# Will this change to a Trainium2 kernel pass its check?

The kernel runs 3 model parts in a row (unet, mamba780, pythia1b) on the 8 cores of one Trainium2 chip. It is written with Tile and Bass and kept as a source tree under src/, which a build step joins into one file. The check builds it, runs it in the instruction-level simulator with the race detector on, and compares the outputs with a reference. The source before the change passes.

## The change

~~~diff
--- a/src/mamba/project.py
+++ b/src/mamba/project.py
@@ -84,14 +84,13 @@
     a.wait_ge(k.dve, 26)
     a.activation(s.gate24[:], s.gate24[:], FN.Silu).then_inc(k.act, 1)
     silu(2)
-    ahead(k, FN.Exp, 2).then_inc(k.act, 1)
 def project(k, loads, rows):
     s = k.s
     x = [getattr(s, f"xf{n}")[:] for n in range(5)]
     with exchange.opened(k, [rows[0], s.bcall[:]], 2) as cc:
         exchange.piece(cc, 0, rows)
         done = {(k.pe, 24): [*x, s.sel5[:], s.wu[:], s.wz[:], s.wdb[:], s.dtap[:], s.btap[:], s.ones[:], s.identf[:], s.u[:], s.ub[:], s.sq[:], s.rt[:], s.xg[:], *k.whole(*range(8))],
-                (k.act, 15): [s.bcl[:]], (k.act, 20): [*x, s.spare[:], s.act3[:], s.gate24[:], s.dtv[:], s.sq[:], s.rbc[:], s.dtc[:], s.mhalf[:], *k.whole(0, 2, 7)],
+                (k.act, 15): [s.bcl[:]], (k.act, 19): [*x, s.spare[:], s.act3[:], s.gate24[:], s.dtv[:], s.sq[:], s.rbc[:], s.dtc[:], s.mhalf[:], *k.whole(0, 2, 7)],
                 (k.dve, 26): [*x, s.xg[:], s.gamf[:], s.u[:], s.ub[:], s.rem[:], s.run[:], s.parts[:], s.hi[:], s.rt[:], s.rbc[:], s.gate24[:], s.ones96[:], s.dtc[:], *k.whole(0, 4, 5, 6, 7)],
                 (k.pool, 1): [s.rt[:], s.mhalf[:]]}
         with k.tc.tile_critical(name="mamba_project", done=done):
--- a/src/mamba/tail.py
+++ b/src/mamba/tail.py
@@ -1,4 +1,5 @@
 from src.common import stream
+from src.common.tables import ahead
 from src.common.turn import turn
 from src.common.types import FN, OP
 from src.common.vectors import G_O
@@ -8,7 +9,7 @@
     nc, s = k.nc, k.s
     t, v, a = nc.tensor, nc.vector, nc.scalar
     every = [s.parts[:], s.pexp[:], s.act3[:], s.vdt[:], s.dtt[:], s.g24[:], s.ex24[:], s.m24[:], s.q24[:], s.ones[:], s.ident[:]]
-    done = {(k.pe, 8): [*every, s.bcall[:], s.nsel[:], s.negmask[:], s.dtv[:], s.identf[:], *k.whole(0, 2, 4, 5, 6)], (k.act, 1): [s.ex24[:], *k.whole(4)],
+    done = {(k.pe, 8): [*every, s.bcall[:], s.nsel[:], s.negmask[:], s.dtv[:], s.identf[:], *k.whole(0, 2, 4, 5, 6)], (k.act, 1): [s.ex24[:], s.spare[:], s.mhalf[:], *k.whole(4)],
             (k.dve, 11): [s.mg24[:]], (k.dve, 13): [*every, s.sel[:], s.w24[:], s.gate24[:], s.skipv[:], s.vm[:], s.ss24[:], *k.whole(0, 2, 5, 6)]}
     with k.tc.tile_critical(name="mamba_tail", done=done):
         stream.issue(k, done, loads, depth=4)
@@ -38,6 +39,7 @@
         for n in range(3):
             m = t.matmul(k.bank(6, 1, TAIL, 32), lhsT=s.ones[:, 0:1], rhs=s.q24[:, n, :], start=n == 0, stop=n == 2)
         m.then_inc(k.pe, 1)
+        ahead(k, FN.Exp, 2)
         a.wait_ge(k.pe, 1)
         a.activation(s.ex24[:], k.bank(4, 128, 3 * N), FN.Exp).then_inc(k.act, 1)
         v.tensor_tensor(s.pexp[:], s.parts[0:96, CUT:T].unsqueeze(1).broadcast_to([96, HEADS, TAIL]), s.sel[0:96, :, 0:TAIL], OP.mult).then_inc(k.dve, 1)
--- a/src/pythia/heads.py
+++ b/src/pythia/heads.py
@@ -40,7 +40,7 @@
     turn(k, k.bank(5, 128, B), s.pp[:, 0:S])
     t.wait_ge(k.dve, 11)
     t.matmul(k.bank(5, 128, B, 32), lhsT=s.ones[0:B, :], rhs=s.dg[:], start=True, stop=True).then_inc(k.pe, 1)
-    t.wait_ge(k.dve, 12)
+    t.wait_ge(k.dve, 13)
     for b in range(B):
         for e in range(2):
             m = t.matmul(k.bank(6, 128, 1, B * e + b), lhsT=s.val[:, b, 128 * e : 128 * e + 128], rhs=s.ptk[:, b : b + 1], start=True, stop=True)
@@ -74,12 +74,13 @@
     v.tensor_scalar(s.pp[:, 0 : S + 1], s.pex[:], s.sm[:, 2:3], None, OP.mult).then_inc(k.dve, 1)
     v.wait_ge(k.dve, 10)
     v.tensor_scalar(s.dg[:], s.ident[0:B, 0:B], s.pp[:, S : S + 1], None, OP.mult).then_inc(k.dve, 1)
+    v.wait_ge(k.pe, 7)
+    biased(s.up[:], 7, 0, UP, bu)
     v.wait_ge(k.pe, 8)
     v.tensor_copy(s.ptk[:], k.bank(5, 128, B)).then_inc(k.dve, 1)
     v.tensor_tensor(s.mixf[:], s.qkv[:, 4:6, :], k.bank(5, 128, B, 32).unsqueeze(1).broadcast_to([128, 2, B]), OP.mult).then_inc(k.dve, 1)
-    biased(s.up[:], 7, 0, UP, bu)
     v.wait_ge(k.pe, 9)
-    v.wait_ge(k.dve, 13)
+    v.wait_ge(k.dve, 14)
     v.tensor_tensor(s.mixk[:], s.mixf[:], k.bank(6, 128, 2 * B).rearrange("p (e b) -> p e b", b=B), OP.add).then_inc(k.dve, 1)
 def heads(k):
     nc, s = k.nc, k.s
@@ -94,6 +95,6 @@
         nc.scalar.wait_ge(k.dve, 8)
         nc.scalar.activation(s.pex[:], k.bank(6, B, S + 1), FN.Exp, bias=s.sm[:, 0:1], accum_out=s.sm[:, 1:2]).then_inc(k.act, 1)
         ahead(k, FN.Gelu_apprx_tanh)
-        nc.scalar.wait_ge(k.dve, 14)
+        nc.scalar.wait_ge(k.dve, 12)
         nc.scalar.activation(s.hid[:], s.up[:], FN.Gelu_apprx_tanh).then_inc(k.act, 1)
 
--- a/src/schedule.py
+++ b/src/schedule.py
@@ -33,11 +33,11 @@
 def mamba(k):
     m_pr.project(k, p_loads.hidden(k), proj.rows(k))
     m_in.local_moves(k)
+    gates.gate(k, 0)
     m_tail.tail(k, p_loads.head(k))
     m_out.send_tail(k)
-    gates.gate(k, 0)
+    gates.gate(k, 1)
     p_in.receive(k, m_out.tail)
-    gates.gate(k, 1)
     gates.gate(k, 2)
     gates.grams(k)
 def pythia(k):
~~~

## Review

The diff moves ahead(k, FN.Exp, 2) from src/mamba/project.py into src/mamba/tail.py, adds s.spare and s.mhalf to the done map of the tail, reorders the gates in src/schedule.py and renumbers DVE waits in src/pythia/heads.py. From the tail hunk: which waits and increments stand around the moved activation, and which tiles does each engine touch in the tail?

~~~text
$ cat -n src/mamba/tail.py | sed -n '1,75p'
1	from src.common import stream
2	from src.common.turn import turn
3	from src.common.types import FN, OP
4	from src.common.vectors import G_O
5	from src.mamba.config import CUT, HEADS, T, TAIL
6	N = HEADS * TAIL
7	def tail(k, loads):
8	    nc, s = k.nc, k.s
9	    t, v, a = nc.tensor, nc.vector, nc.scalar
10	    every = [s.parts[:], s.pexp[:], s.act3[:], s.vdt[:], s.dtt[:], s.g24[:], s.ex24[:], s.m24[:], s.q24[:], s.ones[:], s.ident[:]]
11	    done = {(k.pe, 8): [*every, s.bcall[:], s.nsel[:], s.negmask[:], s.dtv[:], s.identf[:], *k.whole(0, 2, 4, 5, 6)], (k.act, 1): [s.ex24[:], *k.whole(4)],
12	            (k.dve, 11): [s.mg24[:]], (k.dve, 13): [*every, s.sel[:], s.w24[:], s.gate24[:], s.skipv[:], s.vm[:], s.ss24[:], *k.whole(0, 2, 5, 6)]}
13	    with k.tc.tile_critical(name="mamba_tail", done=done):
14	        stream.issue(k, done, loads, depth=4)
15	        t.wait_ge(k.dve, 1)
16	        for b in range(3):
17	            out = k.bank(4, 128, N, N * b).rearrange("p (h t) -> p h t", h=HEADS)
18	            t.matmul(out, lhsT=s.ones[0:96, :], rhs=s.pexp[:], start=True, stop=False)
19	            m = t.matmul(out, lhsT=s.parts[:, 128 * b : 128 * b + 128], rhs=s.nsel[:].unsqueeze(2).broadcast_to([128, HEADS, TAIL]), start=False, stop=b < 2)
20	        t.matmul(out, lhsT=s.ident[:], rhs=s.negmask[:, 128 - TAIL : 128].unsqueeze(1).broadcast_to([128, HEADS, TAIL]), start=False, stop=True).then_inc(k.pe, 1)
21	        for b in range(3):
22	            m = turn(k, k.bank(6, 128, HEADS, 8 * b), s.dtv[0:HEADS, 128 * b : 128 * b + 128])
23	        m.then_inc(k.pe, 1)
24	        for b in range(3):
25	            for q in range(4):
26	                m = t.matmul(k.bank(3, 128, TAIL, TAIL * b), lhsT=s.bcall[:, q, 128 * b : 128 * b + 128], rhs=s.bcall[:, 4 + q, CUT:T], start=q == 0, stop=q == 3)
27	        m.then_inc(k.pe, 1)
28	        for b in range(3):
29	            for n in range(3):
30	                m = turn(k, k.bank(b, 128, 128, 128 * n), s.act3[:, n, 128 * b : 128 * b + 128])
31	            m.then_inc(k.pe, 1)
32	        t.wait_ge(k.dve, 8)
33	        for h in range(HEADS):
34	            for b in range(3):
35	                m = t.matmul(k.bank(5, 128, TAIL, TAIL * (h // 2))[64 * (h % 2) : 64 * (h % 2) + 64], lhsT=s.vdt[:, b, 64 * h : 64 * h + 64], rhs=s.m24[:, b, h, :], start=b == 0, stop=b == 2)
36	        m.then_inc(k.pe, 1)
37	        t.wait_ge(k.dve, 12)
38	        for n in range(3):
39	            m = t.matmul(k.bank(6, 1, TAIL, 32), lhsT=s.ones[:, 0:1], rhs=s.q24[:, n, :], start=n == 0, stop=n == 2)
40	        m.then_inc(k.pe, 1)
41	        a.wait_ge(k.pe, 1)
42	        a.activation(s.ex24[:], k.bank(4, 128, 3 * N), FN.Exp).then_inc(k.act, 1)
43	        v.tensor_tensor(s.pexp[:], s.parts[0:96, CUT:T].unsqueeze(1).broadcast_to([96, HEADS, TAIL]), s.sel[0:96, :, 0:TAIL], OP.mult).then_inc(k.dve, 1)
44	        v.wait_ge(k.pe, 2)
45	        v.tensor_copy(s.dtt[:], k.bank(6, 128, 24).rearrange("p (b h) -> p b h", h=8)[:, :, 0:HEADS]).then_inc(k.dve, 1)
46	        v.wait_ge(k.pe, 3)
47	        v.tensor_copy(s.g24[:], k.bank(3, 128, 3 * TAIL)).then_inc(k.dve, 1)
48	        v.wait_ge(k.dve, 2)
49	        for b in range(3):
50	            v.wait_ge(k.pe, 4 + b)
51	            v.tensor_tensor(s.vdt[:, b, :].rearrange("p (h e) -> p h e", h=HEADS), k.bank(b, 128, T).rearrange("p (h e) -> p h e", h=HEADS),
52	                            s.dtt[:, b, :].unsqueeze(2).broadcast_to([128, HEADS, 64]), OP.mult).then_inc(k.dve, 1)
53	        v.tensor_tensor(s.w24[:], s.act3[:, :, CUT:T], s.skipv[:].unsqueeze(2).broadcast_to([128, 3, TAIL]), OP.mult).then_inc(k.dve, 1)
54	        v.wait_ge(k.act, 1)
55	        v.wait_ge(k.dve, 3)
56	        v.tensor_tensor(s.m24[:], s.ex24[:], s.g24[:].unsqueeze(2).broadcast_to([128, 3, HEADS, TAIL]), OP.mult).then_inc(k.dve, 1)
57	        v.wait_ge(k.pe, 7)
58	        v.wait_ge(k.dve, 7)
59	        v.tensor_tensor(s.w24[:], s.w24[:], k.bank(5, 128, 3 * TAIL).rearrange("p (n t) -> p n t", n=3), OP.add).then_inc(k.dve, 1)
60	        v.wait_ge(k.dve, 9)
61	        v.tensor_mul(s.w24[:], s.w24[:], s.gate24[:]).then_inc(k.dve, 1)
62	        v.wait_ge(k.dve, 10)
63	        v.tensor_tensor(s.mg24[:], s.w24[:], s.vm[:, G_O : G_O + 3].unsqueeze(2).broadcast_to([128, 3, TAIL]), OP.mult).then_inc(k.dve, 1)
64	        v.tensor_mul(s.q24[:], s.w24[:], s.w24[:]).then_inc(k.dve, 1)
65	        v.wait_ge(k.pe, 8)
66	        v.tensor_copy(s.ss24[:], k.bank(6, 1, TAIL, 32)).then_inc(k.dve, 1)
~~~

The tail shows ACT with one increment at src/mamba/tail.py:42 behind the wait on k.pe 1 at line 41, and the moved activation would stand before that wait. Following the name ahead and the tiles spare and mhalf from the diff: which lines in src/ place, write and read s.spare and s.mhalf, and which code calls or defines ahead?

~~~text
$ grep -rnE '\bspare\b|mhalf|\bahead\(|gates?\.gate\(|local_moves|send_tail|gate24' src
src/mamba/gates.py:17:    with k.tc.tile_critical(name="mamba_grams", done={(k.pe, 1): [s.bcall[:]], (k.act, 1): [s.gt[:], *k.whole(0)], (k.act, 2): [s.spare[:], s.mhalf[:]]}):
src/mamba/gates.py:24:        ahead(k, FN.Exp, 3).then_inc(k.act, 1)
src/mamba/intake.py:16:def local_moves(k):
src/mamba/output.py:6:def send_tail(k):
src/mamba/output.py:12:    done = {(k.pe, 2): [s.mg24all[:], s.ss24all[:], s.onesf[:], s.wmo[:]], (k.dve, 2): [s.y1t[:], s.r24[:], s.xres24[:], *k.whole(6, 7)], (k.pool, 1): [s.r24[:], s.mhalf[:]]}
src/mamba/output.py:26:    done = {(k.pool, 1): [s.r2[:], s.mhalf[:]], (k.dve, 2): [s.ssall[:], s.r2[:]]}
src/mamba/tail.py:12:            (k.dve, 11): [s.mg24[:]], (k.dve, 13): [*every, s.sel[:], s.w24[:], s.gate24[:], s.skipv[:], s.vm[:], s.ss24[:], *k.whole(0, 2, 5, 6)]}
src/mamba/tail.py:61:        v.tensor_mul(s.w24[:], s.w24[:], s.gate24[:]).then_inc(k.dve, 1)
src/mamba/project.py:69:    v.tensor_tensor(s.gate24[:], k.bank(5, 128, 3 * TAIL).rearrange("p (n t) -> p n t", n=3), s.rbc[:, CUT:T].unsqueeze(1).broadcast_to([128, 3, TAIL]), OP.mult).then_inc(k.dve, 1)
src/mamba/project.py:75:    ahead(k, FN.Softplus)
src/mamba/project.py:80:    ahead(k, FN.Silu, 1)
src/mamba/project.py:85:    a.activation(s.gate24[:], s.gate24[:], FN.Silu).then_inc(k.act, 1)
src/mamba/project.py:87:    ahead(k, FN.Exp, 2).then_inc(k.act, 1)
src/mamba/project.py:94:                (k.act, 15): [s.bcl[:]], (k.act, 20): [*x, s.spare[:], s.act3[:], s.gate24[:], s.dtv[:], s.sq[:], s.rbc[:], s.dtc[:], s.mhalf[:], *k.whole(0, 2, 7)],
src/mamba/project.py:95:                (k.dve, 26): [*x, s.xg[:], s.gamf[:], s.u[:], s.ub[:], s.rem[:], s.run[:], s.parts[:], s.hi[:], s.rt[:], s.rbc[:], s.gate24[:], s.ones96[:], s.dtc[:], *k.whole(0, 4, 5, 6, 7)],
src/mamba/project.py:96:                (k.pool, 1): [s.rt[:], s.mhalf[:]]}
src/mamba/plan.py:35:    ("gate24", "act", 40512, (128, 3, 24), F32),
src/pythia/intake.py:19:    done = {(k.pe, 1): [s.pn[:], s.ident[:], s.ones[:], *k.whole(6)], (k.dve, 10): [s.ha[:]], (k.dve, 14): [s.hm[:], *used, *k.whole(5)], (k.pool, 1): [s.lmv[:], s.mhalf[:]]}
src/pythia/heads.py:90:            (k.act, 2): [s.hid[:], s.up[:], s.pex[:], s.sm[:], s.spare[:], s.mhalf[:]]}
src/pythia/heads.py:96:        ahead(k, FN.Gelu_apprx_tanh)
src/schedule.py:35:    m_in.local_moves(k)
src/schedule.py:37:    m_out.send_tail(k)
src/schedule.py:38:    gates.gate(k, 0)
src/schedule.py:40:    gates.gate(k, 1)
src/schedule.py:41:    gates.gate(k, 2)
src/common/tables.py:1:def ahead(k, function, n=0):
src/common/tables.py:2:    return k.nc.scalar.activation(k.s.spare[:, n : n + 1], k.s.mhalf[:], function)
src/common/roots.py:3:    return k.nc.gpsimd.tensor_tensor(out, v, k.s.mhalf[0 : v.shape[0]].broadcast_to(list(v.shape)), OP.pow)
src/common/consts.py:9:    ("mhalf", "const", 1152, (128, 1), F32),
src/common/consts.py:10:    ("spare", "const", 1216, (128, 4), F32),
src/common/consts.py:36:    g.memset(s.mhalf[:], -0.5)
src/common/groupnorm.py:43:    return [s.nrm[:], s.uvec[:], s.ga[:], s.gb[:], s.mhalf[:], s.identf[:], s.epsc[:]]
src/unet/intake.py:23:        done = {(k.pe, 5): [s.xt[:], s.vrow_a[:]], (k.pe, 6): [s.ident[:], s.ones[:], *k.whole(5)], (k.act, 3): [s.x0a[:], s.x0b[:], s.x0q[:]], (k.act, 4): [s.hla[:]], (k.act, 5): [s.hlb[:], s.spare[:], *used], (k.dve, 12): [*used, *k.whole(6)], (k.pool, 1): used}
src/unet/intake.py:36:            ahead(k, FN.Silu)
src/unet/qkv.py:12:            (k.act, 3): [s.k1[:], s.vu[:], s.spare[:], s.mhalf[:], *k.whole(0)],
src/unet/qkv.py:22:        ahead(k, FN.Exp)
~~~

The grep showed the mamba_grams region ending its own ahead in column 3 of s.spare at src/mamba/gates.py:24, and ahead at src/common/tables.py:1-2 writing s.spare and reading s.mhalf. The schedule hunk moves gates.gate(k, 0) before the tail and gates.gate(k, 1) before p_in.receive. Following gates.gate from there: which tiles and banks does one gate read and write, and on which engines and semaphores?

~~~text
$ cat -n src/mamba/gates.py | sed -n '1,40p'
1	from src.common.tables import ahead
2	from src.common.types import FN
3	from src.mamba.config import CHUNKS, ORDER, PAIRS, T
4	def gate(k, n):
5	    nc, s = k.nc, k.s
6	    done = {(k.pe, 1): [s.wz[:], s.xg[:]], (k.dve, 1): [s.rbc[:], *k.whole(2)], (k.act, 1): [s.gate[:], s.wtmp[:]]}
7	    with k.tc.tile_critical(name=f"mamba_gate{n}", done=done):
8	        for i, c in enumerate(ORDER):
9	            m = nc.tensor.matmul(k.bank(2 + n % 2, 128, T), lhsT=s.wz[:, c, 128 * n : 128 * n + 128], rhs=s.xg[:, c, :], start=i == 0, stop=i == CHUNKS - 1)
10	        m.then_inc(k.pe, 1)
11	        nc.vector.wait_ge(k.pe, 1)
12	        nc.vector.tensor_mul(s.wtmp[:], k.bank(2 + n % 2, 128, T), s.rbc[:]).then_inc(k.dve, 1)
13	        nc.scalar.wait_ge(k.dve, 1)
14	        nc.scalar.activation(s.gate[:, n, :], s.wtmp[:], FN.Silu).then_inc(k.act, 1)
15	def grams(k):
16	    nc, s = k.nc, k.s
17	    with k.tc.tile_critical(name="mamba_grams", done={(k.pe, 1): [s.bcall[:]], (k.act, 1): [s.gt[:], *k.whole(0)], (k.act, 2): [s.spare[:], s.mhalf[:]]}):
18	        for b, at, n in PAIRS:
19	            for q in range(4):
20	                m = nc.tensor.matmul(k.bank(0, 128, n, at), lhsT=s.bcall[:, q, 128 * b : 128 * b + 128], rhs=s.bcall[:, 4 + q, T - n : T], start=q == 0, stop=q == 3)
21	        m.then_inc(k.pe, 1)
22	        nc.scalar.wait_ge(k.pe, 1)
23	        nc.scalar.copy(s.gt[:], k.bank(0, 128, 768)).then_inc(k.act, 1)
24	        ahead(k, FN.Exp, 3).then_inc(k.act, 1)
~~~

The same grep showed src/mamba/plan.py:35 placing gate24 at 40512 with the shape (128, 3, 24) in F32. Moving gates.gate(k, 0) ahead of the tail could let the memory of the gate overlap a tile that the tail still uses. Following plan.py from that line: which byte offsets hold the tiles of the gate, the tail and project?

~~~text
$ cat -n src/mamba/plan.py | sed -n '1,75p'
1	from src.common.types import BF, F32
2	TENSORS = [
3	    ("wz", "w_mamba", 0, (128, 12, 384), BF),
4	    ("wmo", "w_mamba", 9216, (128, 24, 192), BF),
5	    ("wu", "w_mamba", 18432, (128, 12, 384), BF),
6	    ("wdt", "w_mamba", 33024, (128, 12, 6), BF),
7	    ("wdb", "w_mamba", 33184, (128, 12, 128), BF),
8	    *[(f"xf{n}", "late", 2560 + 1536 * n, (128, 2, 384), BF) for n in range(5)],
9	    ("mgall0", "late", 0, (128, 8, 384), BF),
10	    ("mgall1", "late", 6144, (128, 8, 384), BF),
11	    ("mgall2", "w_mamba", 0, (128, 8, 384), BF),
12	    ("xg", "act", 0, (128, 12, 384), BF),
13	    ("sel5", "w_unet", 15616, (26, 5, 128), BF),
14	    ("act3", "act", 10752, (128, 3, 384), BF),
15	    ("bcall", "w_unet", 4096, (32, 8, 384), BF),
16	    ("gate", "act", 14592, (128, 3, 384), BF),
17	    ("rbc", "act", 16896, (128, 384), F32),
18	    ("parts", "act", 18432, (128, 384), BF),
19	    ("vdt", "act", 19200, (128, 3, 384), BF),
20	    ("gt", "act", 21504, (128, 768), BF),
21	    *[(f"mloc{n}", "act", 23040 + 768 * n, (128, 384), BF) for n in range(3)],
22	    ("xres", "act", 25344, (128, 3, 192), BF),
23	    *[(f"y1_{n}", "act", 26496 + 384 * n, (128, 192), BF) for n in range(3)],
24	    ("u", "act", 27648, (128, 3, 400), BF),
25	    ("ub", "act", 30048, (128, 400), BF),
26	    ("bcl", "act", 30848, (32, 384), BF),
27	    ("sq", "act", 31648, (128, 4, 384), BF),
28	    ("dtv", "act", 34720, (96, 384), F32),
29	    ("run", "act", 36256, (96, 384), F32),
30	    ("rem", "act", 37792, (96, 384), F32),
31	    ("hi", "act", 39328, (96, 384), BF),
32	    ("rt", "act", 40096, (128, 8), F32),
33	    ("dtt", "act", 40128, (128, 3, 6), F32),
34	    ("pexp", "act", 40224, (96, 6, 24), BF),
35	    ("gate24", "act", 40512, (128, 3, 24), F32),
36	    ("xres24", "late", 10240, (24, 192), BF),
37	    ("ones96", "late", 10624, (96, 384), F32),
38	    ("g24", "act", 27648, (128, 3, 24), BF),
39	    ("ex24", "act", 27808, (128, 3, 6, 24), BF),
40	    ("m24", "act", 28672, (128, 3, 6, 24), BF),
41	    ("w24", "act", 29536, (128, 3, 24), F32),
42	    ("q24", "act", 29824, (128, 3, 24), BF),
43	    ("mg24", "act", 29984, (128, 3, 24), BF),
44	    ("ss24", "act", 30144, (1, 24), F32),
45	    ("mg24all", "act", 30240, (128, 8, 72), BF),
46	    ("ss24all", "act", 31392, (8, 24), F32),
47	    ("y1t", "act", 31488, (24, 192), BF),
48	    ("r24", "act", 31872, (24, 2), F32),
49	    ("dx", "act", 27648, (128, 2, 768), BF),
50	    ("mm", "act", 30720, (128, 2, 768), BF),
51	    ("wtmp", "act", 33792, (128, 384), F32),
52	    ("msq", "act", 35328, (128, 384), BF),
53	    ("ssrow", "act", 36096, (128, 9), F32),
54	    ("ssall", "const", 9504, (128, 8, 9), F32),
55	    ("r2", "act", 36160, (128, 6), F32),
56	]
~~~

gates.py:12 writes s.wtmp. plan.py:51 puts wtmp at act 33792 with 384 F32 columns, so it ends at 33792 + 1536 = 35328; plan.py:28 puts dtv at 34720, inside that range, and tail.py:22 reads dtv after the moved gate 0. The hazards are dtv overwritten, banks 2 and 3, the spare column and the heads.py counts. Which code turns the TENSORS tables into tiles and ends their lives?

~~~text
$ grep -rnE 'TENSORS|whole\(self|def whole|def bank|alloc_|__getattr__|\.tile\(|tile_pool|release|dtv|wtmp' src
src/main.py:23:    s = arena.place(nc, [consts.TENSORS, vectors.TENSORS, unet_plan.TENSORS, mamba_plan.TENSORS, pythia_plan.TENSORS])
src/mamba/gates.py:6:    done = {(k.pe, 1): [s.wz[:], s.xg[:]], (k.dve, 1): [s.rbc[:], *k.whole(2)], (k.act, 1): [s.gate[:], s.wtmp[:]]}
src/mamba/gates.py:12:        nc.vector.tensor_mul(s.wtmp[:], k.bank(2 + n % 2, 128, T), s.rbc[:]).then_inc(k.dve, 1)
src/mamba/gates.py:14:        nc.scalar.activation(s.gate[:, n, :], s.wtmp[:], FN.Silu).then_inc(k.act, 1)
src/mamba/tail.py:11:    done = {(k.pe, 8): [*every, s.bcall[:], s.nsel[:], s.negmask[:], s.dtv[:], s.identf[:], *k.whole(0, 2, 4, 5, 6)], (k.act, 1): [s.ex24[:], *k.whole(4)],
src/mamba/tail.py:22:            m = turn(k, k.bank(6, 128, HEADS, 8 * b), s.dtv[0:HEADS, 128 * b : 128 * b + 128])
src/mamba/project.py:94:                (k.act, 15): [s.bcl[:]], (k.act, 20): [*x, s.spare[:], s.act3[:], s.gate24[:], s.dtv[:], s.sq[:], s.rbc[:], s.dtc[:], s.mhalf[:], *k.whole(0, 2, 7)],
src/mamba/plan.py:2:TENSORS = [
src/mamba/plan.py:28:    ("dtv", "act", 34720, (96, 384), F32),
src/mamba/plan.py:51:    ("wtmp", "act", 33792, (128, 384), F32),
src/mamba/steps.py:12:    k.nc.scalar.activation(k.s.dtv[:], k.s.rem[:], FN.Softplus, bias=k.s.dtc[:, 0:1]).then_inc(k.act, 1)
src/mamba/steps.py:16:    v.tensor_scalar(s.rem[:], s.dtv[:], s.dtc[:, 4:5], None, OP.mult).then_inc(k.dve, 1)
src/mamba/ssd.py:42:        a.activation(s.msq[:], s.wtmp[:], FN.Square).then_inc(k.act, 1)
src/mamba/ssd.py:56:        v.scalar_tensor_tensor(s.wtmp[:], s.act3[:, n, :], s.skipv[:, n : n + 1], k.bank(4 + n % 2, 128, T), OP.mult, OP.add).then_inc(k.dve, 1)
src/mamba/ssd.py:58:        v.tensor_mul(s.wtmp[:], s.wtmp[:], s.gate[:, n, :]).then_inc(k.dve, 1)
src/mamba/ssd.py:60:        v.tensor_scalar(getattr(s, f"mloc{n}")[:], s.wtmp[:], s.vm[:, G_O + n : G_O + n + 1], None, OP.mult).then_inc(k.dve, 1)
src/mamba/ssd.py:69:        inner = [s.dx[:], s.mm[:], s.wtmp[:], s.msq[:]]
src/pythia/plan.py:2:TENSORS = [
src/common/kit.py:6:        self.pe, self.act, self.dve, self.pool = (tc.alloc_semaphore(n) for n in ("pe", "act", "dve", "pool"))
src/common/kit.py:7:        self.ring = [tc.alloc_semaphore(f"load{n}") for n in range(16)]
src/common/kit.py:8:        self.small = [tc.alloc_semaphore(f"small{n}") for n in range(9)]
src/common/kit.py:15:    def bank(self, b, rows=128, cols=512, at=0):
src/common/kit.py:18:    def whole(self, *numbers):
src/common/arena.py:19:    nc.alloc_sbuf_tensor("slab_head", [P, 8], F32)
src/common/arena.py:21:    nc.alloc_sbuf_tensor("slab", [P, (TOTAL + 128) // 4], F32)
src/common/arena.py:26:        setattr(s, name, nc.alloc_sbuf_tensor_at(name, list(shape), dtype, offset=base + start + offset))
src/common/arena.py:28:def banks(nc):
src/common/arena.py:31:        pair = nc.alloc_psum_tensor(f"bank{b}", [P, 1024], F32)
src/common/arena.py:33:    return out + [(nc.alloc_psum_tensor(f"bank{b}", [P, 512], F32), 0) for b in range(4, 8)]
src/common/consts.py:2:TENSORS = [
src/common/vectors.py:3:TENSORS = [
src/unet/plan.py:2:TENSORS = [
~~~

Tiles come from src/common/arena.py, where line 26 places each name at base + start + offset with no life limit in the printed lines. Following arena.place from that grep: do dtv and wtmp, both in region act, get one common start, and does any code there check an overlap?

~~~text
$ cat -n src/common/arena.py | sed -n '1,40p'
1	from types import SimpleNamespace
2	from src.common.types import BF, F32, P
3	TOTAL = 212480
4	ZONES = {
5	    "w_unet": (0, 34560),
6	    "w_mamba": (34560, 36256),
7	    "w_pythia": (70816, 77824),
8	    "late": (148640, 12288),
9	    "const": (160928, 10752),
10	    "act": (171680, 40800),
11	}
12	SIZE = {BF: 2, F32: 4}
13	def width(shape, dtype):
14	    n = SIZE[dtype]
15	    for d in shape[1:]:
16	        n *= d
17	    return n
18	def place(nc, plans):
19	    nc.alloc_sbuf_tensor("slab_head", [P, 8], F32)
20	    base = nc.sbuf_base + (-nc.sbuf_base) % 128
21	    nc.alloc_sbuf_tensor("slab", [P, (TOTAL + 128) // 4], F32)
22	    s = SimpleNamespace()
23	    for name, zone, offset, shape, dtype in (row for plan in plans for row in plan):
24	        start, size = ZONES[zone]
25	        assert offset % 32 == 0 and offset + width(shape, dtype) <= size, (name, offset, width(shape, dtype), size)
26	        setattr(s, name, nc.alloc_sbuf_tensor_at(name, list(shape), dtype, offset=base + start + offset))
27	    return s
28	def banks(nc):
29	    out = []
30	    for b in (0, 2):
31	        pair = nc.alloc_psum_tensor(f"bank{b}", [P, 1024], F32)
32	        out += [(pair, 0), (pair, 512)]
33	    return out + [(nc.alloc_psum_tensor(f"bank{b}", [P, 512], F32), 0) for b in range(4, 8)]
~~~

The printed lines leave open who orders two accesses to the same bytes under different names. Following tile_critical from src/mamba/gates.py:7 and alloc_sbuf_tensor_at from src/common/arena.py:26: where in lib/ are the regions handled, and which message covers a read of bytes that another tensor wrote?

~~~text
$ grep -rnE 'def tile_critical|def alloc_sbuf_tensor_at|uninitialized|uninit|stale|another tensor|overwritten|owner|class .*[Rr]ace|overlap' lib/concourse
(library or docs, not printed)
~~~

arena.py:22-26 gives dtv and wtmp one common start for zone act and checks alignment and size but no overlap, so 34720 to 35328 is shared. The grep pointed to lib/concourse/tile_rust.pyi:849 for tile_critical without showing a message on ownership. Following alloc_sbuf_tensor_at and tile_critical: do the docs pages say whether overlapping addresses are ordered, and whether a read of bytes written through another tensor is reported?

~~~text
$ grep -rnE 'alloc_sbuf_tensor_at|tile_critical|another tensor|other tensor|unwritten|never written|clobber|same bytes|uninitiali' docs
(library or docs, not printed)
~~~

The grep pointed to docs/trainium-docs/programming-models/02-tile.md:154, which says that two tensors placed by alloc_sbuf_tensor_at on shared bytes under different names count as aliases, and that Tile orders accesses to them, at the edges of a body and in code that is in none, as it would overlapping accesses to a single tensor, even where the bytes differ. Whether a report follows was not shown. From that line: does the order follow the traced sequence, so that gate 0 writes wtmp before the tail reads dtv?

~~~text
$ cat -n docs/trainium-docs/programming-models/02-tile.md | sed -n '116,182p'
(library or docs, not printed)
~~~

Another open hazard is the renumbered DVE waits of the diff in src/pythia/heads.py. Following those hunks: which count does each of ptk, mixf, up and mixk give in the new order, and does any engine wait in a cycle?

~~~text
$ cat -n src/pythia/heads.py | sed -n '14,93p'
14	        for n in tiles:
15	            for c in range(CHUNKS):
16	                m = t.matmul(k.bank(7, 128, B, B * n), lhsT=s.pup[:, c, 128 * n : 128 * n + 128], rhs=s.hm[:, c, :], start=c == 0, stop=c == CHUNKS - 1)
17	        return m
18	    for n in range(4):
19	        m = columns(n)
20	    m.then_inc(k.pe, 1)
21	    for n in (4, 5):
22	        m = columns(n)
23	    m.then_inc(k.pe, 1)
24	    t.wait_ge(k.dve, 1)
25	    t.matmul(k.bank(5, 128, 2 * B).rearrange("p (n b) -> p n b", b=B), lhsT=s.pswap[:], rhs=s.qkv[:, 0:4:2, :], start=True, stop=True).then_inc(k.pe, 1)
26	    hidden(range(0, 4)).then_inc(k.pe, 1)
27	    t.wait_ge(k.dve, 4)
28	    for b in range(B):
29	        for e in range(2):
30	            m = t.matmul(k.bank(5, 128, 1, b), lhsT=s.kt[:, e, b, :], rhs=s.qb[:, e, b : b + 1], start=e == 0, stop=e == 1)
31	    m.then_inc(k.pe, 1)
32	    hidden(range(4, 6))
33	    t.wait_ge(k.dve, 6)
34	    for e in range(2):
35	        t.matmul(k.bank(6, B, 1, S), lhsT=s.prod[:, e, :], rhs=s.onesf[:, 0:1], start=e == 0, stop=e == 1)
36	    t.wait_ge(k.dve, 7)
37	    turn(k, k.bank(6, B, S), s.st[:]).then_inc(k.pe, 1)
38	    hidden(range(6, 8)).then_inc(k.pe, 1)
39	    t.wait_ge(k.dve, 10)
40	    turn(k, k.bank(5, 128, B), s.pp[:, 0:S])
41	    t.wait_ge(k.dve, 11)
42	    t.matmul(k.bank(5, 128, B, 32), lhsT=s.ones[0:B, :], rhs=s.dg[:], start=True, stop=True).then_inc(k.pe, 1)
43	    t.wait_ge(k.dve, 12)
44	    for b in range(B):
45	        for e in range(2):
46	            m = t.matmul(k.bank(6, 128, 1, B * e + b), lhsT=s.val[:, b, 128 * e : 128 * e + 128], rhs=s.ptk[:, b : b + 1], start=True, stop=True)
47	    m.then_inc(k.pe, 1)
48	def vector_engine(k):
49	    s, v = k.s, k.nc.vector
50	    bq, bu = COLS["b_q"][0], COLS["b_up"][0]
51	    cos, sin = (s.vp[:, COLS[n][0] : COLS[n][0] + 1] for n in ("cos", "sin"))
52	    turned = s.qkv[:, 0:4:2, :]
53	    def biased(dst, bank, n0, n, b0):
54	        src = k.bank(bank, 128, B * n, B * n0).rearrange("p (n b) -> p n b", b=B)
55	        v.tensor_tensor(dst, src, s.vp[:, b0 : b0 + n].unsqueeze(2).broadcast_to([128, n, B]), OP.add).then_inc(k.dve, 1)
56	    v.wait_ge(k.pe, 1)
57	    biased(s.qkv[:, 0:4, :], 6, 0, 4, bq)
58	    v.wait_ge(k.pe, 3)
59	    v.tensor_scalar(s.rtmp[:], k.bank(5, 128, 2 * B).rearrange("p (n b) -> p n b", b=B), sin, None, OP.mult).then_inc(k.dve, 1)
60	    v.wait_ge(k.dve, 2)
61	    v.scalar_tensor_tensor(turned, turned, cos, s.rtmp[:], OP.mult, OP.add).then_inc(k.dve, 1)
62	    v.wait_ge(k.dve, 3)
63	    v.tensor_scalar(s.qb[:], s.qkv[:, 0:2, :], SCALE, None, OP.mult).then_inc(k.dve, 1)
64	    v.scalar_tensor_tensor(s.prod[:], s.qkv[:, 0:2, :], SCALE, s.qkv[:, 2:4, :], OP.mult, OP.mult).then_inc(k.dve, 1)
65	    v.wait_ge(k.pe, 2)
66	    biased(s.qkv[:, 4:6, :], 4, 0, 2, bq + 4)
67	    v.wait_ge(k.pe, 5)
68	    v.tensor_copy(s.st[:], k.bank(5, 128, B)).then_inc(k.dve, 1)
69	    v.wait_ge(k.pe, 6)
70	    v.reduce_max(s.sm[:, 0:1], k.bank(6, B, S + 1), axis=X, negate=True).then_inc(k.dve, 1)
71	    v.wait_ge(k.act, 1)
72	    v.reciprocal(s.sm[:, 2:3], s.sm[:, 1:2]).then_inc(k.dve, 1)
73	    v.wait_ge(k.dve, 9)
74	    v.tensor_scalar(s.pp[:, 0 : S + 1], s.pex[:], s.sm[:, 2:3], None, OP.mult).then_inc(k.dve, 1)
75	    v.wait_ge(k.dve, 10)
76	    v.tensor_scalar(s.dg[:], s.ident[0:B, 0:B], s.pp[:, S : S + 1], None, OP.mult).then_inc(k.dve, 1)
77	    v.wait_ge(k.pe, 8)
78	    v.tensor_copy(s.ptk[:], k.bank(5, 128, B)).then_inc(k.dve, 1)
79	    v.tensor_tensor(s.mixf[:], s.qkv[:, 4:6, :], k.bank(5, 128, B, 32).unsqueeze(1).broadcast_to([128, 2, B]), OP.mult).then_inc(k.dve, 1)
80	    biased(s.up[:], 7, 0, UP, bu)
81	    v.wait_ge(k.pe, 9)
82	    v.wait_ge(k.dve, 13)
83	    v.tensor_tensor(s.mixk[:], s.mixf[:], k.bank(6, 128, 2 * B).rearrange("p (e b) -> p e b", b=B), OP.add).then_inc(k.dve, 1)
84	def heads(k):
85	    nc, s = k.nc, k.s
86	    inner = [s.qkv[:], s.qb[:], s.prod[:], s.st[:], s.pp[:], s.dg[:], s.ptk[:], s.ident[:]]
87	    done = {(k.pe, 3): [s.pq[:], s.pk[:], s.pv[:], s.ha[:]], (k.pe, 7): [s.pup[:], s.hm[:]],
88	            (k.pe, 9): [s.pswap[:], s.identf[:], s.ones[:], s.onesf[:], s.kt[:], s.val[:], *inner, *k.whole(5)],
89	            (k.dve, 15): [*inner, s.vp[:], s.rtmp[:], s.sm[:], s.pex[:], s.mixf[:], s.up[:], s.mixk[:], *k.whole(4, 5, 6, 7)],
90	            (k.act, 2): [s.hid[:], s.up[:], s.pex[:], s.sm[:], s.spare[:], s.mhalf[:]]}
91	    with k.tc.tile_critical(name="pythia_heads", done=done):
92	        tensor_engine(k)
93	        vector_engine(k)
~~~

By 02-tile.md:153-154, in a section with done= Tile holds a body instruction back until earlier work on its tensors is finished, and at the edges of the body it orders alloc_sbuf_tensor_at aliases as one tensor, so the tail's dtv read waits for gate 0. heads.py lines 57-83 give up 12, ptk 13, mixf 14, mixk 15 after the change, matching waits 13, 14 and 12. Still open from the shared dtv bytes: does any doc page say the simulator reports reading bytes another tensor wrote last?

~~~text
$ grep -rnE 'last wr(ote|itten)|bad read|(simulator|interpreter|CoreSim|MultiCoreSim).*(NaN|poison|alias|garbage|stale|undefined|unwritten|owner)|belongs to|reads? .*(different|another|other) (tensor|handle|name)' docs
(library or docs, not printed)
~~~

docs/trainium-docs/memories/02-psum.md:166-170 describes the simulator's model of PSUM; those lines do not show what SBUF does. The verdict between wrong values and bad read hangs on that for dtv. Which lines in lib/concourse name a simulator check on reads of memory that was unwritten or last written through a different tensor?

~~~text
$ grep -rnE 'potentially conflicting|last[_ ]writ|never been written|not been written|(read|reads|reading)[^.]{0,40}(unwritten|uninit)|track_(init|writes)|conflicting (tensor|write)|currently holds|different tensor' lib/concourse
(library or docs, not printed)
~~~

The last grep pointed to lib/concourse/bass_interp_rust.pyi:461-462: with check_uninitialized_reads at its default, True, reading unwritten bytes, or bytes that another tensor wrote last, raises. That answers the question left open between wrong values and a bad read for dtv. The question for the check: does the first dtv read in the tail raise once gate 0 has written wtmp?

## Verdict

1. The change runs gate 0 before the tail instead of after send_tail, moves the Exp table load and renumbers DVE waits in heads.py.
2. Memory: plan.py:51 puts wtmp at act 33792, 384 F32 columns, ending at 33792 + 1536 = 35328. plan.py:28 puts dtv at 34720. arena.py:24-26 gives both one zone start, so 34720 to 35328 is shared: 608 bytes, 152 dtv columns.
3. steps.py:12 writes dtv; tail.py:21-22 reads it on PE, partitions from 0, for three 128-column blocks. Previously gate 0 wrote wtmp (gates.py:12) after that read. Now it writes before it, over 128 partitions. The grep showed no later dtv write.
4. Tile orders accesses to alloc_sbuf_tensor_at aliases at section edges like overlapping accesses to one tensor (02-tile.md:153-154), so this is no race: the dtv read of the tail waits and then meets wtmp bytes in blocks 0 and 1.
5. With check_uninitialized_reads at its default, the simulator raises on a read of bytes that another tensor wrote last (bass_interp_rust.pyi:461-462), so a bad read weighs above wrong values.
6. heads.py: up 12, ptk 13, mixf 14, mixk 15 match the new waits; bank 7 is finished at k.pe 7 (line 38), and nothing before that waits on DVE 12. This hazard is closed.
7. The moved Exp load precedes tail.py:42 on ACT, whose increment covers spare and mhalf. This is closed on those lines. The full ACT count of project, 19, was not read and stays open.

Forecast: bad read.

## The check

~~~text
tile_stack_unet_mamba780_pythia1b.py: 41 modules, 1608 lines
E   concourse.bass_interp.WorkerFailure: Worker process crashed during simulation: 1 (exit code 1), 2 (exit code 1), 4 (exit code 1), 5 (exit code 1), 6 (exit code 1), 7 (exit code 1), 8 (exit code 1)
E   Worker 1 raised RuntimeError: Attempt to read data for sbuf tensor timed_kernel/dtv_211 (id: 125) accessed memory that's potentially conflicting with
E     - timed_kernel/wtmp_234 (debug: Some(OpDebugInfo(OpDebugInfoData { op_name: None, tensorizer_id: None, filename: Some("tile_stack_unet_mamba780_pythia1b.py"), lineno: Some(1427), bass_funcname: Some("common_arena__place"), kernel_name: Some("test_tile_stack_unet_mamba780_pythia1b:timed_kernel"), 
E    [len(self.mem_ids) = 193]
E   caused by RuntimeError: in instruction I-2053: OpDebugInfo(OpDebugInfoData { op_name: None, tensorizer_id: None, filename: Some("tile_stack_unet_mamba780_pythia1b.py"), lineno: Some(136), bass_funcname: Some("common_turn__turn"), kernel_name: Some("test_tile_stack_unet_mamba780_pythia1b:timed_kernel"), 
E   (The other workers' errors are in this exception's `raised`, and on stderr.)
1 failed
~~~

## Finding the cause

The run answered the question: worker 1 raised on reading dtv where wtmp had written, inside turn. One cure that keeps gate 0 early is to separate dtv and wtmp. src/mamba/plan.py:29 puts run at act 36256 with 384 F32 columns, exactly the width of wtmp. Which tensors of every plan lie in zone act, and do any others share 36256 to 37792?

~~~text
$ grep -rnE '"act", ' src
src/mamba/plan.py:12:    ("xg", "act", 0, (128, 12, 384), BF),
src/mamba/plan.py:14:    ("act3", "act", 10752, (128, 3, 384), BF),
src/mamba/plan.py:16:    ("gate", "act", 14592, (128, 3, 384), BF),
src/mamba/plan.py:17:    ("rbc", "act", 16896, (128, 384), F32),
src/mamba/plan.py:18:    ("parts", "act", 18432, (128, 384), BF),
src/mamba/plan.py:19:    ("vdt", "act", 19200, (128, 3, 384), BF),
src/mamba/plan.py:20:    ("gt", "act", 21504, (128, 768), BF),
src/mamba/plan.py:21:    *[(f"mloc{n}", "act", 23040 + 768 * n, (128, 384), BF) for n in range(3)],
src/mamba/plan.py:22:    ("xres", "act", 25344, (128, 3, 192), BF),
src/mamba/plan.py:23:    *[(f"y1_{n}", "act", 26496 + 384 * n, (128, 192), BF) for n in range(3)],
src/mamba/plan.py:24:    ("u", "act", 27648, (128, 3, 400), BF),
src/mamba/plan.py:25:    ("ub", "act", 30048, (128, 400), BF),
src/mamba/plan.py:26:    ("bcl", "act", 30848, (32, 384), BF),
src/mamba/plan.py:27:    ("sq", "act", 31648, (128, 4, 384), BF),
src/mamba/plan.py:28:    ("dtv", "act", 34720, (96, 384), F32),
src/mamba/plan.py:29:    ("run", "act", 36256, (96, 384), F32),
src/mamba/plan.py:30:    ("rem", "act", 37792, (96, 384), F32),
src/mamba/plan.py:31:    ("hi", "act", 39328, (96, 384), BF),
src/mamba/plan.py:32:    ("rt", "act", 40096, (128, 8), F32),
src/mamba/plan.py:33:    ("dtt", "act", 40128, (128, 3, 6), F32),
src/mamba/plan.py:34:    ("pexp", "act", 40224, (96, 6, 24), BF),
src/mamba/plan.py:35:    ("gate24", "act", 40512, (128, 3, 24), F32),
src/mamba/plan.py:38:    ("g24", "act", 27648, (128, 3, 24), BF),
src/mamba/plan.py:39:    ("ex24", "act", 27808, (128, 3, 6, 24), BF),
src/mamba/plan.py:40:    ("m24", "act", 28672, (128, 3, 6, 24), BF),
src/mamba/plan.py:41:    ("w24", "act", 29536, (128, 3, 24), F32),
src/mamba/plan.py:42:    ("q24", "act", 29824, (128, 3, 24), BF),
src/mamba/plan.py:43:    ("mg24", "act", 29984, (128, 3, 24), BF),
src/mamba/plan.py:44:    ("ss24", "act", 30144, (1, 24), F32),
src/mamba/plan.py:45:    ("mg24all", "act", 30240, (128, 8, 72), BF),
src/mamba/plan.py:46:    ("ss24all", "act", 31392, (8, 24), F32),
src/mamba/plan.py:47:    ("y1t", "act", 31488, (24, 192), BF),
src/mamba/plan.py:48:    ("r24", "act", 31872, (24, 2), F32),
src/mamba/plan.py:49:    ("dx", "act", 27648, (128, 2, 768), BF),
src/mamba/plan.py:50:    ("mm", "act", 30720, (128, 2, 768), BF),
src/mamba/plan.py:51:    ("wtmp", "act", 33792, (128, 384), F32),
src/mamba/plan.py:52:    ("msq", "act", 35328, (128, 384), BF),
src/mamba/plan.py:53:    ("ssrow", "act", 36096, (128, 9), F32),
src/mamba/plan.py:55:    ("r2", "act", 36160, (128, 6), F32),
src/pythia/plan.py:20:    ("pn", "act", 36288, (24, 1536), BF),
(66 lines in all)
~~~

The first listing covers placement; placement alone does not show how long run, rem and hi of src/mamba/plan.py:29-31 live. Following those names: which lines in src/ read or write s.run, s.rem and s.hi, and does any lie in a section after project, where wtmp would be written?

~~~text
$ grep -rnE 's\.(run|rem|hi|dtv|wtmp|msq)\b' src
src/mamba/gates.py:6:    done = {(k.pe, 1): [s.wz[:], s.xg[:]], (k.dve, 1): [s.rbc[:], *k.whole(2)], (k.act, 1): [s.gate[:], s.wtmp[:]]}
src/mamba/gates.py:12:        nc.vector.tensor_mul(s.wtmp[:], k.bank(2 + n % 2, 128, T), s.rbc[:]).then_inc(k.dve, 1)
src/mamba/gates.py:14:        nc.scalar.activation(s.gate[:, n, :], s.wtmp[:], FN.Silu).then_inc(k.act, 1)
src/mamba/tail.py:12:    done = {(k.pe, 8): [*every, s.bcall[:], s.nsel[:], s.negmask[:], s.dtv[:], s.identf[:], *k.whole(0, 2, 4, 5, 6)], (k.act, 1): [s.ex24[:], s.spare[:], s.mhalf[:], *k.whole(4)],
src/mamba/tail.py:23:            m = turn(k, k.bank(6, 128, HEADS, 8 * b), s.dtv[0:HEADS, 128 * b : 128 * b + 128])
src/mamba/project.py:63:    v.tensor_mul(s.rem[:], k.bank(6, 96, T), s.rbc[0:96]).then_inc(k.dve, 1)
src/mamba/project.py:93:                (k.act, 15): [s.bcl[:]], (k.act, 19): [*x, s.spare[:], s.act3[:], s.gate24[:], s.dtv[:], s.sq[:], s.rbc[:], s.dtc[:], s.mhalf[:], *k.whole(0, 2, 7)],
src/mamba/project.py:94:                (k.dve, 26): [*x, s.xg[:], s.gamf[:], s.u[:], s.ub[:], s.rem[:], s.run[:], s.parts[:], s.hi[:], s.rt[:], s.rbc[:], s.gate24[:], s.ones96[:], s.dtc[:], *k.whole(0, 4, 5, 6, 7)],
src/mamba/steps.py:12:    k.nc.scalar.activation(k.s.dtv[:], k.s.rem[:], FN.Softplus, bias=k.s.dtc[:, 0:1]).then_inc(k.act, 1)
src/mamba/steps.py:16:    v.tensor_scalar(s.rem[:], s.dtv[:], s.dtc[:, 4:5], None, OP.mult).then_inc(k.dve, 1)
src/mamba/steps.py:18:    v.tensor_tensor_scan(s.run[:], s.ones96[:], s.rem[:], 0.0, OP.mult, OP.add).then_inc(k.dve, 1)
src/mamba/steps.py:20:    v.tensor_copy(s.parts[0:96], s.run[:]).then_inc(k.dve, 1)
src/mamba/steps.py:22:    v.tensor_tensor(s.rem[:], s.run[:], s.parts[0:96], OP.subtract).then_inc(k.dve, 1)
src/mamba/steps.py:24:    v.tensor_copy(s.parts[32:64], s.rem[32:64]).then_inc(k.dve, 1)
src/mamba/steps.py:25:    v.tensor_copy(s.hi[64:96], s.rem[64:96]).then_inc(k.dve, 1)
src/mamba/steps.py:27:    v.tensor_tensor(s.parts[64:96], s.rem[64:96], s.hi[64:96], OP.subtract).then_inc(k.dve, 1)
src/mamba/ssd.py:28:            m = t.matmul(k.bank(6, 128, 1, 3 * a + tt), lhsT=s.msq[:, 128 * tt : 128 * tt + 128], rhs=s.ones[:, 0:1], start=True, stop=True)
src/mamba/ssd.py:42:        a.activation(s.msq[:], s.wtmp[:], FN.Square).then_inc(k.act, 1)
src/mamba/ssd.py:56:        v.scalar_tensor_tensor(s.wtmp[:], s.act3[:, n, :], s.skipv[:, n : n + 1], k.bank(4 + n % 2, 128, T), OP.mult, OP.add).then_inc(k.dve, 1)
src/mamba/ssd.py:58:        v.tensor_mul(s.wtmp[:], s.wtmp[:], s.gate[:, n, :]).then_inc(k.dve, 1)
src/mamba/ssd.py:60:        v.tensor_scalar(getattr(s, f"mloc{n}")[:], s.wtmp[:], s.vm[:, G_O + n : G_O + n + 1], None, OP.mult).then_inc(k.dve, 1)
src/mamba/ssd.py:69:        inner = [s.dx[:], s.mm[:], s.wtmp[:], s.msq[:]]
~~~

The listing showed pn of src/pythia/plan.py:20 at act 36288, so a wtmp at 36256 would cross pn, and steps.py:16-27 showed run, rem and hi in project steps, with no tail line naming them. A swap of dtv and run is the candidate. Following pn: which lines write and read s.pn, and is it a transfer target?

~~~text
$ grep -rnE 's\.pn\b|"pn"|m_out\.tail|\bpn\b' src
src/pythia/intake.py:18:    used = [s.yg[:], s.lst[:], s.lmv[:], s.pn[:], s.hwa[:], s.hwm[:], s.vp[:]]
src/pythia/intake.py:19:    done = {(k.pe, 1): [s.pn[:], s.ident[:], s.ones[:], *k.whole(6)], (k.dve, 10): [s.ha[:]], (k.dve, 14): [s.hm[:], *used, *k.whole(5)], (k.pool, 1): [s.lmv[:], s.mhalf[:]]}
src/pythia/intake.py:33:        v.tensor_scalar(s.pn[:], s.yg[:, 0:1536], s.lmv[:, 0:1], s.lmv[:, 3:4], OP.subtract, OP.mult).then_inc(k.dve, 1)
src/pythia/intake.py:37:            m = turn(k, k.bank(5, 128, B, B * c), s.pn[:, 128 * c : 128 * c + 128])
src/pythia/plan.py:20:    ("pn", "act", 36288, (24, 1536), BF),
src/schedule.py:40:    p_in.receive(k, m_out.tail)
~~~

The zone act listing stopped at 40 of 66 lines, after src/pythia/plan.py:20. The swap changes who shares bytes with dtv and run, so the rest of the table is needed. Following that file: which other pythia tensors lie in zone act, at which offsets and widths?

~~~text
$ grep -rnE '"act", ' src/pythia/plan.py
20:    ("pn", "act", 36288, (24, 1536), BF),
21:    ("hm", "act", 39360, (128, 16, 24), BF),
~~~

tail.py:23 reads dtv, and send_tail follows the tail in the changed schedule. Following pn: in which section of src/pythia/intake.py is pn, which would share bytes with a moved dtv, written?

~~~text
$ cat -n src/pythia/intake.py | sed -n '1,60p'
1	import concourse.bass as bass
2	from src.common import exchange, stream
3	from src.common.roots import inverse_root
4	from src.common.turn import turn
5	from src.common.types import OP
6	from src.common.vectors import COLS
7	from src.common.warm import busy
8	from src.pythia.config import B, EPS
9	def receive(k, make):
10	    s = k.s
11	    dst = s.yg[:, 0:1536].rearrange("b (r f) -> b r f", r=8)
12	    with exchange.opened(k, [dst], 1) as cc:
13	        make(k)
14	        exchange.gather(k, cc, [(dst, s.y1t[:], "R p f -> S p R f", None)])
15	def norm(k, loads):
16	    nc, s = k.nc, k.s
17	    v = nc.vector
18	    used = [s.yg[:], s.lst[:], s.lmv[:], s.pn[:], s.hwa[:], s.hwm[:], s.vp[:]]
19	    done = {(k.pe, 1): [s.pn[:], s.ident[:], s.ones[:], *k.whole(6)], (k.dve, 10): [s.ha[:]], (k.dve, 14): [s.hm[:], *used, *k.whole(5)], (k.pool, 1): [s.lmv[:], s.mhalf[:]]}
20	    with k.tc.tile_critical(name="pythia_norm", done=done):
21	        stream.issue(k, done, loads, [(k.dve, 1)])
22	        for c in range(3):
23	            v.bn_stats(s.lst[:, c, :], s.yg[:, 512 * c : 512 * c + 512]).then_inc(k.dve, 1)
24	        v.wait_ge(k.dve, 1)
25	        v.tensor_copy(s.lst[:, 3, :], s.lst[:, 0, :]).then_inc(k.dve, 1)
26	        v.wait_ge(k.dve, 4)
27	        v.bn_aggr(s.lmv[:, 0:2], s.lst[:]).then_inc(k.dve, 1)
28	        v.wait_ge(k.dve, 5)
29	        v.tensor_scalar(s.lmv[:, 2:3], s.lmv[:, 1:2], EPS, None, OP.add).then_inc(k.dve, 1)
30	        nc.gpsimd.wait_ge(k.dve, 6)
31	        inverse_root(k, s.lmv[:, 3:4], s.lmv[:, 2:3]).then_inc(k.pool, 1)
32	        v.wait_ge(k.pool, 1)
33	        v.tensor_scalar(s.pn[:], s.yg[:, 0:1536], s.lmv[:, 0:1], s.lmv[:, 3:4], OP.subtract, OP.mult).then_inc(k.dve, 1)
34	        busy(k, 8, 6)
35	        nc.tensor.wait_ge(k.dve, 7)
36	        for c in range(12):
37	            m = turn(k, k.bank(5, 128, B, B * c), s.pn[:, 128 * c : 128 * c + 128])
38	        m.then_inc(k.pe, 1)
39	        v.wait_ge(k.pe, 1)
40	        turned = k.bank(5, 128, 12 * B).rearrange("p (c b) -> p c b", b=B)
41	        for n, (dst, hw, g, b) in enumerate(((s.ha, s.hwa, "g_a", "b_a"), (s.hm, s.hwm, "g_m", "b_m"))):
42	            g0, b0 = COLS[g][0], COLS[b][0]
43	            for lo, hi in ((0, 12), (12, 16)):
44	                v.tensor_tensor(hw[:, lo:hi, :], turned[:, 0 : hi - lo, :], s.vp[:, g0 + lo : g0 + hi].unsqueeze(2).broadcast_to([128, hi - lo, B]), OP.mult).then_inc(k.dve, 1)
45	            v.wait_ge(k.dve, 9 + 3 * n)
46	            v.tensor_tensor(dst[:], hw[:], s.vp[:, b0 : b0 + 16].unsqueeze(2).broadcast_to([128, 16, B]), OP.add).then_inc(k.dve, 1)
47	        v.tensor_copy(s.yg[:, 1536:2048], s.yg[:, 0:512]).then_inc(k.dve, 1)
48	def residual(k):
49	    nc, s = k.nc, k.s
50	    for n, name in enumerate(("b_o", "b_down")):
51	        nc.sync.dma_start(out=s.bsl[:, n, :], in_=k.i["pythia1b_" + name][:].unsqueeze(0).broadcast_to([B, 256]))
52	    nc.sync.dma_start(out=s.xsl[:], in_=s.yg[:, bass.ds(k.pid * 256, 256)])
53	    with k.tc.tile_critical(name="pythia_residual", done={(k.dve, 2): [s.xb[:], s.bsl[:], s.xsl[:]]}):
54	        nc.vector.tensor_tensor(s.xb[:], s.bsl[:, 0, :], s.bsl[:, 1, :], OP.add).then_inc(k.dve, 1)
55	        nc.vector.wait_ge(k.dve, 1)
56	        nc.vector.tensor_tensor(s.xb[:], s.xb[:], s.xsl[:], OP.add).then_inc(k.dve, 1)
~~~

pn is written by DVE in src/pythia/intake.py:33, inside the norm section; those lines showed no transfer into pn, and hm at 39360 lies beyond 37792. Next, from the truncated act listing: which unet tensors in zone act share 34720 to 37792 with dtv and run, the two tiles that a swap would exchange?

~~~text
$ grep -rnE '"act", ' src/unet/plan.py
8:    *[(f"ha{n}", "act", 2048 * n, (128, 2, 512), BF) for n in range(5)],
9:    *[(f"hb{n}", "act", 10240 + 2048 * n, (128, 2, 512), BF) for n in range(5)],
10:    ("mixo_all", "act", 10240, (128, 8, 512), BF),
11:    ("mixs_all", "act", 18432, (64, 8, 256), BF),
12:    ("x1a", "act", 22528, (128, 512), F32),
13:    ("x1b", "act", 24576, (32, 512), F32),
14:    ("x0a", "act", 26624, (128, 512), BF),
15:    ("x0b", "act", 27648, (32, 512), BF),
16:    ("x0q", "act", 28672, (128, 128), BF),
17:    ("hla", "act", 28928, (128, 512), BF),
18:    ("hlb", "act", 29952, (32, 512), BF),
19:    ("pb", "act", 30976, (128, 512), BF),
20:    ("qtmp", "act", 30976, (64, 256), F32),
21:    ("nrm", "act", 32000, (128, 32), F32),
22:    ("xt", "act", 32128, (128, 4, 160), BF),
23:    ("q0", "act", 33408, (128, 512), BF),
24:    ("q1", "act", 34432, (128, 512), BF),
25:    ("qs", "act", 35456, (128, 256), BF),
26:    ("k0", "act", 35968, (128, 512), BF),
27:    ("k1", "act", 36992, (128, 512), BF),
28:    ("ks", "act", 38016, (128, 512), BF),
29:    ("negm", "act", 39040, (128, 12), BF),
30:    ("rec", "act", 39072, (128, 12), F32),
31:    ("vaug", "act", 39168, (128, 4, 3, 66), BF),
~~~

The swap also changes what dtv overwrites when Softplus writes it inside project, where ordering the instructions within the body is left to the kernel (02-tile.md:169). From the steps.py lines in the earlier grep: in which order are dtv and run written?

~~~text
$ cat -n src/mamba/project.py | sed -n '44,108p'
44	    t.wait_ge(k.dve, 14)
45	    for j in range(4):
46	        m = t.matmul(k.bank(1, 32, T), lhsT=s.btap[LOW, j, :], rhs=s.ub[LOW, UH - 3 + j : UH - 3 + j + T], start=j == 0, stop=j == 3)
47	    m.then_inc(k.pe, 1)
48	    conv(0)
49	    t.wait_ge(k.dve, 13)
50	    conv(1)
51	    for n in range(3):
52	        for i, c in enumerate(ORDER):
53	            m = t.matmul(k.bank(5, 128, TAIL, TAIL * n), lhsT=s.wz[:, c, 128 * n : 128 * n + 128], rhs=s.xg[:, c, CUT:T], start=i == 0, stop=i == CHUNKS - 1)
54	    m.then_inc(k.pe, 1)
55	    t.wait_ge(k.act, 13)
56	    conv(2)
57	def vector_engine(k):
58	    s, v = k.s, k.nc.vector
59	    intake.gains(k)
60	    intake.root(k, pe=17, dve=12)
61	    v.wait_ge(k.act, 13)
62	    v.tensor_mul(s.ub[LOW, UH : UH + T], k.bank(6, 128, T)[LOW], s.rbc[LOW]).then_inc(k.dve, 1)
63	    v.tensor_mul(s.rem[:], k.bank(6, 96, T), s.rbc[0:96]).then_inc(k.dve, 1)
64	    for n in range(3):
65	        v.wait_ge(k.pe, READY[n])
66	        v.tensor_mul(s.u[:, n, UH : UH + T], k.bank(BANK[n], 128, T), s.rbc[:]).then_inc(k.dve, 1)
67	    steps.running_sum(k, act=14, dve=18)
68	    v.wait_ge(k.pe, 23)
69	    v.tensor_tensor(s.gate24[:], k.bank(5, 128, 3 * TAIL).rearrange("p (n t) -> p n t", n=3), s.rbc[:, CUT:T].unsqueeze(1).broadcast_to([128, 3, TAIL]), OP.mult).then_inc(k.dve, 1)
70	def scalar_engine(k):
71	    s, a = k.s, k.nc.scalar
72	    def silu(n):
73	        a.wait_ge(k.pe, DONE[n])
74	        a.activation(s.act3[:, n, :], k.bank(CONV[n], 128, T), FN.Silu).then_inc(k.act, 1)
75	    ahead(k, FN.Softplus)
76	    intake.squares(k)
77	    a.wait_ge(k.pe, 19)
78	    a.copy(s.rbc[:], k.bank(3, 128, T)).then_inc(k.act, 1)
79	    steps.positive(k, dve=15)
80	    ahead(k, FN.Silu, 1)
81	    a.wait_ge(k.pe, 20)
82	    a.activation(s.bcl[:], k.bank(1, 32, T), FN.Silu).then_inc(k.act, 1)
83	    silu(0), silu(1)
84	    a.wait_ge(k.dve, 26)
85	    a.activation(s.gate24[:], s.gate24[:], FN.Silu).then_inc(k.act, 1)
86	    silu(2)
87	def project(k, loads, rows):
88	    s = k.s
89	    x = [getattr(s, f"xf{n}")[:] for n in range(5)]
90	    with exchange.opened(k, [rows[0], s.bcall[:]], 2) as cc:
91	        exchange.piece(cc, 0, rows)
92	        done = {(k.pe, 24): [*x, s.sel5[:], s.wu[:], s.wz[:], s.wdb[:], s.dtap[:], s.btap[:], s.ones[:], s.identf[:], s.u[:], s.ub[:], s.sq[:], s.rt[:], s.xg[:], *k.whole(*range(8))],
93	                (k.act, 15): [s.bcl[:]], (k.act, 19): [*x, s.spare[:], s.act3[:], s.gate24[:], s.dtv[:], s.sq[:], s.rbc[:], s.dtc[:], s.mhalf[:], *k.whole(0, 2, 7)],
94	                (k.dve, 26): [*x, s.xg[:], s.gamf[:], s.u[:], s.ub[:], s.rem[:], s.run[:], s.parts[:], s.hi[:], s.rt[:], s.rbc[:], s.gate24[:], s.ones96[:], s.dtc[:], *k.whole(0, 4, 5, 6, 7)],
95	                (k.pool, 1): [s.rt[:], s.mhalf[:]]}
96	        with k.tc.tile_critical(name="mamba_project", done=done):
97	            stream.issue(k, done, loads, [(k.dve, 10)], depth=4)
98	            tensor_engine(k)
99	            vector_engine(k)
100	            scalar_engine(k)
101	        exchange.piece(cc, 1, (s.bcall[:], s.bcl[:], "R p f -> S p R f", None))
~~~

The project lines show dtv written at ACT count 14 (after rbc at 13), then bcl 15, two silu 16 and 17, gate24 18, last silu 19, which matches the new done value 19. steps.py:18 writes run after dtv, and its grep lines lie in project steps. Unet tiles q1, qs, k0 and k1 share these bytes. Does exchanging the offsets of dtv and run let the check pass?

The message names dtv, read inside turn, as conflicting with bytes of wtmp. src/mamba/plan.py:51 holds wtmp at act 33792 to 35328 and line 28 holds dtv from 34720, so 608 bytes are shared. Project writes dtv (steps.py:12); the schedule hunk then runs gate 0 ahead of the tail, so gates.py:12 writes wtmp before PE reads dtv at tail.py:23. Formerly gate 0 followed send_tail, after that read. run, of equal shape and type at 36256, is used in steps.py:18-22 and finished at k.dve 26 of project, with no reader in the tail or later in the grep. Exchanging the two offsets puts run under wtmp and dtv at 36256 to 37792. pn also lies there, but intake.py:33 writes it in the norm section, after the mamba tail in src/schedule.py likely.

~~~diff
--- a/src/mamba/plan.py
+++ b/src/mamba/plan.py
@@ -25,8 +25,8 @@
     ("ub", "act", 30048, (128, 400), BF),
     ("bcl", "act", 30848, (32, 384), BF),
     ("sq", "act", 31648, (128, 4, 384), BF),
-    ("dtv", "act", 34720, (96, 384), F32),
-    ("run", "act", 36256, (96, 384), F32),
+    ("dtv", "act", 36256, (96, 384), F32),
+    ("run", "act", 34720, (96, 384), F32),
     ("rem", "act", 37792, (96, 384), F32),
     ("hi", "act", 39328, (96, 384), BF),
     ("rt", "act", 40096, (128, 8), F32),
~~~

The build likely accepts the kernel and all 8 cores run through the tail, since dtv no longer shares bytes with wtmp. Outputs likely match the reference. The remaining risk is an order with unet tiles k0 and k1 or with pn that the alias rule does not cover.

~~~text
tile_stack_unet_mamba780_pythia1b.py: 41 modules, 1608 lines
Relative error of output 0 in the simulator: 3.061e-03
Relative error of output 1 in the simulator: 4.607e-03
Relative error of output 2 in the simulator: 5.421e-03
1 passed
~~~

## Why

In src/mamba/plan.py, wtmp occupied act bytes 33792 to 35328 and dtv began at 34720, so they shared 608 bytes. The changed src/schedule.py put gate 0, which writes wtmp (gates.py:12), between project, which writes dtv (steps.py:12), and the tail, whose PE reads dtv through turn. The first run stopped on that read, naming wtmp as conflicting. Exchanging the offsets of dtv and run, with every other edit kept, passed; this took dtv off wtmp's bytes and put run there, whose uses all lie in project, before gate 0. In these runs, dtv and wtmp on shared bytes held with the tail's dtv read ahead of gate 0 and failed with gate 0 between dtv's write and that read, while on separate bytes the early gate 0 held.

Read before the verdict: src/mamba/tail.py:1-75, src/mamba/gates.py:1-40, src/mamba/plan.py:1-75, src/common/arena.py:1-40, docs/trainium-docs/programming-models/02-tile.md:116-182, src/pythia/heads.py:14-93.
